# Will this change to a Trainium2 kernel pass its check?

The kernel runs 3 model parts in a row (fnetb, mingru, cerebras) on the 8 cores of one Trainium2 chip. It is written with Tile and Bass and kept as a source tree under src/, which a build step joins into one file. The check builds it, runs it in the instruction-level simulator with the race detector on, and compares the outputs with a reference. The source before the change passes.

## The change

~~~diff
--- a/src/common/arena.py
+++ b/src/common/arena.py
@@ -14,7 +14,7 @@
 BANK_BYTES = 2048
 BANKS = {
     "time": (0, 1), "mix": (2, 3, 4), "width": (5, 6),
-    "columns": (7, 2, 3), "rows": (0, 1), "heads": (6,), "place": (2,),
+    "columns": (7,), "rows": (0, 1), "heads": (6,), "place": (2,),
     "turn": (4, 5, 2, 3), "keys": (6, 7, 0, 1),
     "up": (0, 1, 2, 3), "gate": (0, 1), "update": (2, 3),
     "ends": (4, 5),
--- a/src/common/consts.py
+++ b/src/common/consts.py
@@ -2,24 +2,22 @@
 from concourse import bass
 from concourse.masks import make_identity
 from src.common.env import BF16, CORES, F32, P
-from src.common.vectors import COLUMNS, CUTS, EARLY_ROWS, ROWS, count, load_vectors
+from src.common.vectors import COLUMNS, EARLY_ROWS, ROWS, column, load_vectors
 NOT_BEFORE = 8
 PLAN = {
     "ident": ("const", 0, [P], BF16),
     "ident32": ("const", 256, [P], F32),
     "ones": ("const", 768, [P], BF16),
-    "place_row": ("const", 1024, [NOT_BEFORE], F32),
-    "columns_0": ("const", 1088, [count(COLUMNS[: CUTS[1]])], F32),
-    "columns_1": ("const", 1184, [count(COLUMNS[CUTS[1] : CUTS[2]])], F32),
-    "columns_2": ("const", 1280, [count(COLUMNS[CUTS[2] :])], F32),
+    "columns": ("const", 1024, [COLUMNS], F32),
     "rows": ("const", 1536, [sum(n for _, n in ROWS)], BF16),
+    "place_row": ("const", 7488, [NOT_BEFORE], F32),
     "minus_half": ("const", 7520, [1], F32),
     "place_short": ("const", 7552, [NOT_BEFORE], BF16),
     "place": ("const", 7584, [NOT_BEFORE], F32),
-    "own_column": ("const", 1056, [8], BF16),
-    "column_rows_0": ("act", 6144, [P * count(COLUMNS[: CUTS[1]])], BF16),
-    "column_rows_1": ("val", 36864, [P * count(COLUMNS[CUTS[1] : CUTS[2]])], BF16),
-    "column_rows_2": ("wb", 16384, [P * count(COLUMNS[CUTS[2] :])], BF16),
+    "own_column": ("const", 7616, [8], BF16),
+    "narrow": ("act", 6144, [6 * P], BF16),
+    "wide": ("act", 7680, [12 * P], BF16),
+    "by_block": ("wb", 16384, [12 * P], BF16),
     "heads": ("act", 29440, [P], BF16),
     "zeros": ("zero", 0, [192], BF16),
     "early_rows": ("wb", 30208, [sum(n for _, n in EARLY_ROWS)], BF16),
@@ -46,15 +44,13 @@
         self.zeros = arena.take("const.zeros")
         nc.gpsimd.memset(self.zeros[:], 0.0)
     def column(self, name, block=0, n=1):
-        columns, first, size = self.vectors.where[name]
-        assert block + n <= size
-        return columns[:, first + block : first + block + n]
-    def tile_of(self, name):
-        return self.vectors.where[name][0]
+        return column(self.vectors, name, block, n)
     def row(self, name, first=0, n=None):
-        rows, start, size = self.vectors.where[name]
+        rows, start, size = self.vectors.rows[name]
         n = size - first if n is None else n
         return rows[:, start + first : start + first + n]
+    def tile_of(self, name):
+        return self.vectors.rows[name][0] if name in self.vectors.rows else self.vectors.columns
     def number(self, engine):
         if engine not in self.numbers:
             self.numbers[engine] = engine.partition_id()
--- a/src/common/vectors.py
+++ b/src/common/vectors.py
@@ -1,58 +1,66 @@
 from types import SimpleNamespace
 from src.common.env import ACT, BF16, P
 from src.common.products import every
-COLUMNS = (
-    ("fnetb_g_a0", 6), ("fnetb_b_a0", 6), ("fnetb_b_m0up", 12),
-    ("mingru_g_a", 6), ("mingru_b_u", 6), ("mingru_b_f", 6), ("mingru_g_m", 6),
-    ("cerebras_g_a", 12), ("cerebras_b_a", 12),
-    ("cerebras_g_m", 12), ("cerebras_b_m", 12), ("cerebras_b_up", 6),
-)
-BY_BLOCK = ("cerebras_g_a", "cerebras_b_a")
+PACKS = {
+    "narrow": (6, 8, ("fnetb_g_a0", "fnetb_b_a0", "mingru_g_a", "mingru_b_u", "mingru_b_f", "mingru_g_m", "cerebras_b_up")),
+    "wide": (12, 4, ("fnetb_b_m0up", "cerebras_g_m", "cerebras_b_m")),
+    "by_block": (12, 2, ("cerebras_g_a", "cerebras_b_a")),
+}
+COLUMNS = sum(blocks * pitch for blocks, pitch, _ in PACKS.values())
 ROWS = (
     ("fnetb_b_m0down", 768), ("mingru_b_o", 768), ("cerebras_b_o", 192), ("cerebras_b_v", 384), ("cerebras_b_down", 192),
 )
 HEADS = ("cerebras_b_q", "cerebras_b_k")
 EARLY_ROWS = (("fnetb_g_b0", 768), ("fnetb_b_b0", 768))
-CUTS = (0, 3, 7, len(COLUMNS))
-def count(columns):
-    return sum(n for _, n in columns)
 def load_vectors(env, engine):
     ins, take = env.ins, env.arena.take
-    where, loads, tiles = {}, [], []
-    wide = [(name, n * P) for name, n in COLUMNS]
-    parts = [(f"const.column_rows_{i}", wide[CUTS[i] : CUTS[i + 1]]) for i in range(3)]
-    for tile, names in (("const.early_rows", EARLY_ROWS), *parts, ("const.rows", ROWS)):
-        tile = take(tile, parts=1)
-        tiles.append(tile)
+    rows, packs, loads = {}, {}, []
+    as_row = lambda name: ins[name].rearrange("(o n) -> o n", o=1)
+    for pack, (_, _, names) in PACKS.items():
+        packs[pack] = take(f"const.{pack}", parts=len(names))
+        loads += [(packs[pack][i : i + 1, :], as_row(name)) for i, name in enumerate(names)]
+    tiles = [take("const.early_rows", parts=1), take("const.rows", parts=1)]
+    for tile, names in zip(tiles, (EARLY_ROWS, ROWS)):
         at = 0
         for name, n in names:
-            loads.append((tile[:, at : at + n], ins[name].rearrange("(o n) -> o n", o=1)))
-            where[name] = (tile, at, n)
+            loads.append((tile[:, at : at + n], as_row(name)))
+            rows[name] = (tile, at, n)
             at += n
     heads = take("const.heads", parts=6)
     loads += [(heads[3 * i : 3 * i + 3, :], ins[name].rearrange("(h e) -> h e", e=P)) for i, name in enumerate(HEADS)]
     sem = env.tc.alloc_semaphore("vectors")
-    with env.tc.tile_critical(done={(sem, 16 * len(loads)): [tile[:] for tile in (*tiles, heads)]}):
+    with env.tc.tile_critical(done={(sem, 16 * len(loads)): [tile[:] for tile in (*packs.values(), *tiles, heads)]}):
         for out, in_ in loads:
             engine.dma_start(out=out, in_=in_).then_inc(sem, 16)
-    return SimpleNamespace(where=where, heads=heads, waiting=[])
-def spread_columns(env, part):
+    return SimpleNamespace(rows=rows, packs=packs, heads=heads, columns=None, sums=None)
+def spread_columns(env):
     v = env.consts.vectors
-    first, last = CUTS[part : part + 2]
-    sums = env.arena.bank("columns", part, [count(COLUMNS[first:last])])
-    tile = env.arena.take(f"const.columns_{part}")
-    v.waiting.append((tile, sums))
+    v.sums = env.arena.bank("columns", 0, [COLUMNS], BF16)
     at = 0
-    for name, n in COLUMNS[first:last]:
-        row, begin, size = v.where[name]
-        for k in range(n):
-            block = slice(k * P, (k + 1) * P) if name in BY_BLOCK else every(n, k, 0, size)
-            env.nc.tensor.matmul(sums[:, at + k : at + k + 1], row[:, begin:][:, block], env.consts.ones[:, :1], start=True, stop=True)
-        v.where[name] = (tile, at, n)
-        at += n
+    for name, (blocks, pitch, names) in PACKS.items():
+        n = len(names)
+        for k in range(blocks):
+            block = slice(k * P, (k + 1) * P) if name == "by_block" else every(blocks, k)
+            first = at + k * pitch
+            env.nc.tensor.transpose(v.sums[:, first : first + n], v.packs[name][:, block], env.consts.ident[:n, :n])
+        at += blocks * pitch
 def keep_columns(env):
-    tile, sums = env.consts.vectors.waiting.pop(0)
-    env.nc.vector.tensor_copy(tile[:], sums[:])
+    v = env.consts.vectors
+    v.columns = env.arena.take("const.columns")
+    at = 0
+    for blocks, pitch, names in PACKS.values():
+        out, source = (t[:, at : at + blocks * pitch].rearrange("p (k r) -> p k r", r=pitch)[:, :, : len(names)] for t in (v.columns, v.sums))
+        env.nc.vector.tensor_copy(out, source)
+        at += blocks * pitch
+def column(vectors, name, block, n):
+    at = 0
+    for blocks, pitch, names in PACKS.values():
+        if name in names:
+            assert block + n <= blocks
+            first = at + block * pitch + names.index(name)
+            return vectors.columns[:, first : first + (n - 1) * pitch + 1 : pitch]
+        at += blocks * pitch
+    raise KeyError(name)
 def turn_heads(env):
     turned = env.arena.bank("heads", 0, [2, 3], dtype=BF16)
     env.nc.tensor.transpose(turned[:].rearrange("p v h -> p (v h)"), env.consts.vectors.heads[:], env.consts.ident[:6, :6])
--- a/src/fnetb/norm_a.py
+++ b/src/fnetb/norm_a.py
@@ -10,8 +10,7 @@
     port = env.exchange.begin(x1=x1[OTHER][:], theirs=theirs[:], h=h[:, OTHER, :])
     moments, rstd = mean_and_rstd(env, x, EPS)
     center(env, [normed[:, c * CHUNK : (c + 1) * CHUNK] for c in range(2)], x, moments, rstd)
-    for _ in range(2):
-        keep_columns(env)
+    keep_columns(env)
     outs = [x1[OWN][:, m * P : (m + 1) * P] for m in range(BLOCKS)]
     turn_out(env, normed[:], outs, "fnetb_g_a0", "fnetb_b_a0")
     port.go(port.swap("x1", x1[OWN][:]))
--- a/src/fnetb/norm_b.py
+++ b/src/fnetb/norm_b.py
@@ -1,7 +1,6 @@
 from src.common.env import ALU
 from src.common.halves import add_halves
 from src.common.norms import mean_and_rstd
-from src.common.vectors import keep_columns
 from src.fnetb.config import CHUNK, EPS
 def norm_b(env):
     nc = env.nc
@@ -11,6 +10,5 @@
     moments, rstd = mean_and_rstd(env, [total[:, c * CHUNK : (c + 1) * CHUNK] for c in range(2)], EPS)
     nc.vector.scalar_tensor_tensor(total[:], total[:], moments[:, 0:1], gain[:], ALU.subtract, ALU.mult)
     nc.vector.scalar_tensor_tensor(y[:], total[:], rstd[:], bias[:], ALU.mult, ALU.add)
-    keep_columns(env)
     env.put(y0=y)
 
--- a/src/mingru/recurrence.py
+++ b/src/mingru/recurrence.py
@@ -24,16 +24,17 @@
     for c in range(INNER_BLOCKS):
         gate, update = project(env, w_f, c, slot, "gate"), project(env, w_u, c, slot, "update")
         k, f, b_u = keep[:, c, slot, :], runs[:, 1, c, slot, :], consts.column("mingru_b_u", c)
-        nc.scalar.activation(k, gate[:], ACT.Tanh, bias=bias[:, c : c + 1], scale=0.5)
         if c % 2:
+            nc.scalar.activation(k, gate[:], ACT.Tanh, bias=bias[:, c : c + 1], scale=0.5)
             nc.gpsimd.tensor_scalar(f, k, -0.5, 0.5, ALU.mult, ALU.add)
             nc.gpsimd.tensor_scalar(k, k, 0.5, 0.5, ALU.mult, ALU.add)
             nc.vector.scalar_tensor_tensor(f, update[:], b_u, f, ALU.add, ALU.mult)
         else:
             rest = take("mingru.rest", (c // 2 + slot) % 2)
+            nc.scalar.activation(rest[:], gate[:], ACT.Tanh, bias=bias[:, c : c + 1], scale=0.5)
+            nc.scalar.activation(k, rest[:], ACT.Copy, bias=0.5, scale=0.5)
             nc.scalar.activation(f, update[:], ACT.Identity, bias=b_u)
-            nc.gpsimd.tensor_scalar(rest[:], k, -0.5, 0.5, ALU.mult, ALU.add)
-            nc.gpsimd.tensor_scalar(k, k, 0.5, 0.5, ALU.mult, ALU.add)
+            nc.gpsimd.tensor_scalar(rest[:], rest[:], -0.5, 0.5, ALU.mult, ALU.add)
             nc.gpsimd.tensor_tensor(f, f, rest[:], ALU.mult)
         if c:
             scans(c - 1)
--- a/src/schedule.py
+++ b/src/schedule.py
@@ -64,9 +64,8 @@
     ("c.load", keys_in(2, 4)),
     ("m.load", mingru_loads.load_gate),
     ("c.load", keys_in(4, 7)),
-    ("f.columns", lambda env: spread_columns(env, 0)),
-    ("f.columns", lambda env: spread_columns(env, 1)),
-    ("warm", warm(4, 1)),
+    ("f.columns", spread_columns),
+    ("warm", warm(16, 1)),
     ("f.norm_a", fnetb_norm_a),
     ("table", table(ACT.Gelu_apprx_tanh)),
     ("f.up", fnetb_up),
@@ -74,12 +73,12 @@
     ("f.rows", fnetb_loads.spread_rows),
     ("m.place", lambda env: env.consts.spread_place()),
     ("table", table(ACT.Silu)),
-    ("f.columns", lambda env: spread_columns(env, 2)),
+    ("c.keys", keys_turned(0, "aa")),
     ("m.load", mingru_loads.load_up_and_down),
     ("c.load", values_in(5, 9)),
     ("f.norm_b", norm_b),
     ("m.place", lambda env: env.consts.keep_place()),
-    ("m.norm_a", lambda env: mingru_norm_a(env, keys_turned(0, "aa"))),
+    ("m.norm_a", lambda env: mingru_norm_a(env, keys_turned(2, "aa"))),
     ("m.scans", lambda env: scans(env, OWN)),
     ("m.begin", begin_out),
     ("m.scans", lambda env: scans(env, OTHER)),
@@ -88,7 +87,7 @@
     ("m.side", lambda env: side_branch(env, 2, 6)),
     ("m.weigh", weigh_scans),
     ("c.bias", cerebras_loads.pick_biases),
-    ("c.keys", keys_turned(2, "aaa")),
+    ("c.keys", keys_turned(4, "aaaa")),
     ("m.start", start_states),
     ("c.load", keys_in(7, 8)),
     ("c.load", cerebras_loads.load_q),
@@ -96,8 +95,8 @@
     ("m.finish", finish_scans),
     ("m.out", out_proj),
     ("hold", hold("m.theirs")),
-    ("c.keys", keys_turned(5, "aada")),
-    ("m.norm_m", lambda env: mingru_norm_m(env, keys_turned(9, "aaa"), warm(24, 1))),
+    ("c.keys", keys_turned(8, "aa")),
+    ("m.norm_m", lambda env: mingru_norm_m(env, keys_turned(10, "aaa"), warm(24, 1))),
     ("c.load", keys_in(8, 12)),
     ("c.load", values_in(0, 5)),
     ("c.load", values_in(9, 11)),
@@ -108,10 +107,10 @@
     ("m.down", mingru_down),
     ("c.clear", lambda env: clear_weights(env, 0)),
     ("c.clear", clear_slots),
-    ("c.keys", keys_turned(12, "aadaada")),
+    ("c.keys", keys_turned(13, "aaaa")),
     ("c.load", values_in(11, 12)),
     ("c.hand_over", hand_over),
-    ("c.keys", keys_turned(19, "adada")),
+    ("c.keys", keys_turned(17, "adadada")),
     ("warm", warm(24)),
     ("c.norm_a", cerebras_norm_a),
     ("hold", hold("x")),
~~~

## Review

The diff moves the banks of "columns" to bank 7 alone and places new tiles narrow, wide, by_block and columns by region and offset. This look at src/common/arena.py, the file of the first hunk, asks how take, bank and parts place a tile, and what happens when two tiles share bytes or a bank.

~~~text
$ cat -n src/common/arena.py | sed -n '1,80p'
1	from math import prod
2	from concourse import bass
3	from src.common.env import BF16, F32, P
4	ZONES = {
5	    "const": (0, 8192),
6	    "key": (8192, 49152),
7	    "val": (57344, 49152),
8	    "wa": (106496, 36864),
9	    "wb": (143360, 36864),
10	    "act": (180224, 30720),
11	    "zero": (210944, 384),
12	}
13	SIZE = {BF16: 2, F32: 4}
14	BANK_BYTES = 2048
15	BANKS = {
16	    "time": (0, 1), "mix": (2, 3, 4), "width": (5, 6),
17	    "columns": (7, 2, 3), "rows": (0, 1), "heads": (6,), "place": (2,),
18	    "turn": (4, 5, 2, 3), "keys": (6, 7, 0, 1),
19	    "up": (0, 1, 2, 3), "gate": (0, 1), "update": (2, 3),
20	    "ends": (4, 5),
21	    "other": (2, 3), "own": (4, 5),
22	    "query": (0, 1), "key": (4, 5), "new": (6, 7), "scores": (2, 3), "value": (0, 1), "weights": (4, 5),
23	    "attended": (0, 1), "mixed": (6, 7), "out": (0,), "down": (4, 5, 6), "sum": (0,), "bias": (7,), "warm": (7, 1),
24	}
25	class Arena:
26	    def __init__(self, tc, stack, plans):
27	        self.sbuf = stack.enter_context(tc.tile_pool(name="arena", bufs=1))
28	        self.psum = stack.enter_context(tc.tile_pool(name="banks", bufs=1, space=bass.MemoryType.PSUM))
29	        self.small_pool = stack.enter_context(tc.tile_pool(name="small", bufs=2))
30	        self.plan = {f"{layer}.{name}": spec for layer, plan in plans.items() for name, spec in plan.items()}
31	        for name, (zone, at, shape, dtype, *copies) in self.plan.items():
32	            need = prod(shape) * SIZE[dtype] * (copies[0] if copies else 1)
33	            assert at % 32 == 0 and at + need <= ZONES[zone][1], f"{name} does not fit in zone {zone}: {at} + {need}"
34	        self.serial = 0
35	    def label(self, name):
36	        self.serial += 1
37	        return f"{name.replace('.', '_')}_{self.serial}"
38	    def take(self, name, copy=0, parts=P):
39	        zone, at, shape, dtype, *copies = self.plan[name]
40	        assert copy < (copies[0] if copies else 1)
41	        offset = ZONES[zone][0] + at + copy * prod(shape) * SIZE[dtype]
42	        label = self.label(name)
43	        return self.sbuf.tile([parts, *shape], dtype, name=label, tag=label, offset=offset)
44	    def take_all(self, name):
45	        return [self.take(name, i) for i in range(self.plan[name][4])]
46	    def bank(self, purpose, turn=0, shape=(512,), dtype=F32, parts=P):
47	        assert prod(shape) * SIZE[dtype] <= BANK_BYTES
48	        label = self.label(f"ps_{purpose}")
49	        bank = BANKS[purpose][turn % len(BANKS[purpose])]
50	        return self.psum.tile([parts, *shape], dtype, name=label, tag=label, offset=bank * BANK_BYTES)
51	    def small(self, tag, shape, dtype=F32, parts=P):
52	        return self.small_pool.tile([parts, *shape], dtype, name=tag, tag=tag)
~~~

Arena lines 38-43 place a tile by zone and offset under a fresh tag, with no overlap check; lines 46-50 do the same for banks. COLUMNS gives 48+48+24=120 floats, 480 bytes from 1024. This grep asks which plan entries of src/ lie in zones const, act, wb and key.

~~~text
$ grep -rnE '\("(const|act|wb|key)", ' src
src/common/consts.py:8:    "ident": ("const", 0, [P], BF16),
src/common/consts.py:9:    "ident32": ("const", 256, [P], F32),
src/common/consts.py:10:    "ones": ("const", 768, [P], BF16),
src/common/consts.py:11:    "place_row": ("const", 1024, [NOT_BEFORE], F32),
src/common/consts.py:12:    "columns_0": ("const", 1088, [count(COLUMNS[: CUTS[1]])], F32),
src/common/consts.py:13:    "columns_1": ("const", 1184, [count(COLUMNS[CUTS[1] : CUTS[2]])], F32),
src/common/consts.py:14:    "columns_2": ("const", 1280, [count(COLUMNS[CUTS[2] :])], F32),
src/common/consts.py:15:    "rows": ("const", 1536, [sum(n for _, n in ROWS)], BF16),
src/common/consts.py:16:    "minus_half": ("const", 7520, [1], F32),
src/common/consts.py:17:    "place_short": ("const", 7552, [NOT_BEFORE], BF16),
src/common/consts.py:18:    "place": ("const", 7584, [NOT_BEFORE], F32),
src/common/consts.py:19:    "own_column": ("const", 1056, [8], BF16),
src/common/consts.py:20:    "column_rows_0": ("act", 6144, [P * count(COLUMNS[: CUTS[1]])], BF16),
src/common/consts.py:22:    "column_rows_2": ("wb", 16384, [P * count(COLUMNS[CUTS[2] :])], BF16),
src/common/consts.py:23:    "heads": ("act", 29440, [P], BF16),
src/common/consts.py:25:    "early_rows": ("wb", 30208, [sum(n for _, n in EARLY_ROWS)], BF16),
src/fnetb/plan.py:4:    "x": ("key", 0, [2, WIDTH], BF16, 4),
src/fnetb/plan.py:5:    "width": ("key", 12288, [2, 2, WIDTH], BF16, 3),
src/fnetb/plan.py:6:    "time": ("key", 30720, [2, TOKENS], BF16),
src/fnetb/plan.py:7:    "turned_time": ("key", 34816, [TIME_BLOCKS, 256], BF16),
src/fnetb/plan.py:8:    "x_own": ("key", 38912, [WIDTH], BF16),
src/fnetb/plan.py:9:    "mixed": ("key", 40448, [BLOCKS, 256], BF16),
src/fnetb/plan.py:12:    "normed": ("act", 0, [WIDTH], BF16),
src/fnetb/plan.py:13:    "x1": ("act", 3072, [WIDTH], BF16, 2),
src/fnetb/plan.py:14:    "hidden": ("act", 6144, [HIDDEN_BLOCKS, 128], BF16, 2),
src/fnetb/plan.py:15:    "mine": ("act", 12288, [WIDTH], BF16),
src/fnetb/plan.py:16:    "theirs": ("act", 15360, [WIDTH], BF16),
src/fnetb/plan.py:17:    "sum": ("act", 18432, [WIDTH], F32),
src/fnetb/plan.py:18:    "gain": ("act", 24576, [WIDTH], BF16),
src/fnetb/plan.py:19:    "bias": ("act", 26112, [WIDTH], BF16),
src/fnetb/plan.py:20:    "y": ("act", 27648, [WIDTH], BF16),
src/mingru/plan.py:9:    "w_gate": ("wb", 0, [3, HALF_HIDDEN], BF16, BLOCKS // 3),
src/mingru/plan.py:10:    "w_up": ("wb", 12288, [3, HALF_HIDDEN], BF16, BLOCKS // 3),
src/mingru/plan.py:11:    "w_down": ("wb", 24576, [4, WIDTH], BF16, HIDDEN_BLOCKS // 4),
src/mingru/plan.py:17:    "ends": ("const", 7648, [2, INNER_BLOCKS, 2], F32),
src/mingru/plan.py:18:    "factors": ("const", 7744, [INNER_BLOCKS, 8], F32),
src/mingru/plan.py:19:    "fold": ("const", 7936, [INNER_BLOCKS, 8], F32),
src/mingru/plan.py:20:    "start": ("const", 8128, [2, INNER_BLOCKS], F32),
src/mingru/plan.py:21:    "all_ends": ("act", 3072, [4, 128], F32),
src/mingru/plan.py:22:    "ends_rows": ("act", 5120, [128], F32),
(84 lines in all)
~~~

Arena lines 17-23 list banks: "keys" and "columns" both use bank 7, and "turn" uses 4, 5, 2, 3. This look at src/schedule.py, changed by the diff in its keys_turned ranges, asks what order of steps stands around f.columns, f.norm_a, f.norm_b and the c.keys steps.

~~~text
$ cat -n src/schedule.py | sed -n '36,115p'
36	from src.mingru.out_proj import out_proj
37	from src.mingru.recurrence import finish_scans, side_branch, weigh_scans
38	def keys_in(first, last):
39	    return lambda env: load_keys(env, range(first, last))
40	def keys_turned(first, engines):
41	    return lambda env: turn_keys(env, range(first, first + len(engines)), engines)
42	def values_in(first, last):
43	    return lambda env: load_values(env, range(first, last))
44	def hold(mark):
45	    return lambda env: env.stream.hold(mark)
46	def depth(loads):
47	    return lambda env: env.stream.shorten(loads)
48	def table(function):
49	    return lambda env: load_table(env, function)
50	def warm(products, turn=0):
51	    return lambda env: warm_up(env, products, turn)
52	STAGES = (
53	    ("f.load", fnetb_loads.load_transform),
54	    ("short", lambda env: env.stream.shorten()),
55	    ("f.load", fnetb_loads.load_up),
56	    ("f.load", fnetb_loads.load_down),
57	    ("m.load", mingru_loads.load_gates),
58	    ("warm", warm(36)),
59	    ("f.turn", turn_time),
60	    ("f.mix_time", mix_time),
61	    ("f.mix_width", mix_width),
62	    ("c.load", keys_in(0, 2)),
63	    ("m.load", mingru_loads.load_side_and_out),
64	    ("c.load", keys_in(2, 4)),
65	    ("m.load", mingru_loads.load_gate),
66	    ("c.load", keys_in(4, 7)),
67	    ("f.columns", lambda env: spread_columns(env, 0)),
68	    ("f.columns", lambda env: spread_columns(env, 1)),
69	    ("warm", warm(4, 1)),
70	    ("f.norm_a", fnetb_norm_a),
71	    ("table", table(ACT.Gelu_apprx_tanh)),
72	    ("f.up", fnetb_up),
73	    ("f.down", fnetb_down),
74	    ("f.rows", fnetb_loads.spread_rows),
75	    ("m.place", lambda env: env.consts.spread_place()),
76	    ("table", table(ACT.Silu)),
77	    ("f.columns", lambda env: spread_columns(env, 2)),
78	    ("m.load", mingru_loads.load_up_and_down),
79	    ("c.load", values_in(5, 9)),
80	    ("f.norm_b", norm_b),
81	    ("m.place", lambda env: env.consts.keep_place()),
82	    ("m.norm_a", lambda env: mingru_norm_a(env, keys_turned(0, "aa"))),
83	    ("m.scans", lambda env: scans(env, OWN)),
84	    ("m.begin", begin_out),
85	    ("m.scans", lambda env: scans(env, OTHER)),
86	    ("m.side", lambda env: side_branch(env, 0, 2)),
87	    ("m.ends", send_ends),
88	    ("m.side", lambda env: side_branch(env, 2, 6)),
89	    ("m.weigh", weigh_scans),
90	    ("c.bias", cerebras_loads.pick_biases),
91	    ("c.keys", keys_turned(2, "aaa")),
92	    ("m.start", start_states),
93	    ("c.load", keys_in(7, 8)),
94	    ("c.load", cerebras_loads.load_q),
95	    ("c.load", cerebras_loads.load_kv),
96	    ("m.finish", finish_scans),
97	    ("m.out", out_proj),
98	    ("hold", hold("m.theirs")),
99	    ("c.keys", keys_turned(5, "aada")),
100	    ("m.norm_m", lambda env: mingru_norm_m(env, keys_turned(9, "aaa"), warm(24, 1))),
101	    ("c.load", keys_in(8, 12)),
102	    ("c.load", values_in(0, 5)),
103	    ("c.load", values_in(9, 11)),
104	    ("m.begin", begin_down),
105	    ("m.gate_up", gate_up),
106	    ("c.clear", clear_query),
107	    ("c.clear", lambda env: clear_weights(env, 1)),
108	    ("m.down", mingru_down),
109	    ("c.clear", lambda env: clear_weights(env, 0)),
110	    ("c.clear", clear_slots),
111	    ("c.keys", keys_turned(12, "aadaada")),
112	    ("c.load", values_in(11, 12)),
113	    ("c.hand_over", hand_over),
114	    ("c.keys", keys_turned(19, "adada")),
115	    ("warm", warm(24)),
~~~

The zone listing shows fnetb hidden at act 6144 over narrow and wide, w_up of mingru over by_block, and mingru ends at const 7648 above own_column; schedule.py lines 40-41 show that keys_turned calls turn_keys. This grep asks where turn_keys, load_keys and the users of column, tile_of and place_row stand.

~~~text
$ grep -rnE 'turn_keys|load_keys|def every|\.column\(|tile_of|keep_columns|\.waiting|vectors\.where|own_column|place_row' src
src/schedule.py:6:from src.cerebras.cache import load_keys, load_values, turn_keys
src/schedule.py:39:    return lambda env: load_keys(env, range(first, last))
src/schedule.py:41:    return lambda env: turn_keys(env, range(first, first + len(engines)), engines)
src/common/products.py:1:def every(n, i, first=0, last=None):
src/common/consts.py:11:    "place_row": ("const", 1024, [NOT_BEFORE], F32),
src/common/consts.py:19:    "own_column": ("const", 1056, [8], BF16),
src/common/consts.py:38:        self.own_column = arena.take("const.own_column")
src/common/consts.py:39:        nc.vector.reduce_max(self.own_column[:], self.ident32[:].rearrange("p (i s) -> p s i", s=8), axis=env.axis_x)
src/common/consts.py:49:        columns, first, size = self.vectors.where[name]
src/common/consts.py:52:    def tile_of(self, name):
src/common/consts.py:53:        return self.vectors.where[name][0]
src/common/consts.py:55:        rows, start, size = self.vectors.where[name]
src/common/consts.py:69:        self.place_row = env.arena.take("const.place_row", parts=1)
src/common/consts.py:71:        with env.tc.tile_critical(done={(sem, 32): [self.place_row[:], self.x_own[:]]}):
src/common/consts.py:73:            env.nc.scalar.dma_start(out=self.place_row[:], in_=table[bass.ds(number, 1), :]).then_inc(sem, 16)
src/common/consts.py:77:        nc.vector.tensor_copy(short[:], self.place_row[:])
src/common/vectors.py:44:    v.waiting.append((tile, sums))
src/common/vectors.py:53:def keep_columns(env):
src/common/vectors.py:54:    tile, sums = env.consts.vectors.waiting.pop(0)
src/fnetb/down.py:15:                                 [x1[OWN], c.ident, c.ones, c.tile_of("fnetb_b_m0down")]))
src/fnetb/norm_a.py:5:from src.common.vectors import keep_columns
src/fnetb/norm_a.py:14:        keep_columns(env)
src/fnetb/up.py:12:            steps.append((pairs, hidden[slot][:, f, :], c.column("fnetb_b_m0up", f)))
src/fnetb/up.py:13:    tiles = uses(read=[*w_up.tiles, *x1], written=hidden, biases=[c.tile_of("fnetb_b_m0up")])
src/fnetb/norm_b.py:4:from src.common.vectors import keep_columns
src/fnetb/norm_b.py:14:    keep_columns(env)
src/mingru/recurrence.py:17:        nc.vector.tensor_scalar(bias[:], consts.column("mingru_b_f", 0, INNER_BLOCKS), FORGET_BIAS, 0.5, ALU.add, ALU.mult)
src/mingru/recurrence.py:26:        k, f, b_u = keep[:, c, slot, :], runs[:, 1, c, slot, :], consts.column("mingru_b_u", c)
src/mingru/out_proj.py:21:                            [y0, consts.ident, consts.ones, consts.tile_of("mingru_b_o")], mark="m.theirs")
src/cerebras/norm_a.py:12:        done = nc.vector.tensor_scalar(h[:, 0, m, :], columns[:, m % 6, :], c.column("cerebras_g_a", m),
src/cerebras/norm_a.py:13:                                       c.column("cerebras_b_a", m), ALU.mult, ALU.add)
src/cerebras/hand_over.py:14:    nc, normed, own = env.nc, env.arena.take("cerebras.normed"), env.arena.take("cerebras.own_columns")
src/cerebras/plan.py:24:    "own_columns": ("act", 21504, [HALF_WIDTH // 128, 128], BF16),
src/cerebras/up.py:10:        steps.append((pairs, hidden[:, f, :], c.column("cerebras_b_up", f)))
src/cerebras/up.py:11:    tiles = uses(read=[*w_up.tiles, h], written=[hidden], biases=[c.tile_of("cerebras_b_up")])
src/cerebras/cache.py:24:def load_keys(env, chunks):
src/cerebras/cache.py:37:def turn_keys(env, groups, engines):
src/cerebras/softmax.py:30:    mask = env.consts.own_column[:].unsqueeze(1).broadcast_to([P, 8 * n, 8])
~~~

The grep puts turn_keys at src/common's neighbour src/cerebras/cache.py line 37 and load_keys at line 24; no reader of column before keep_columns is visible yet. This look asks which slots the chunks of load_keys use, where turn_keys writes, and which order one group needs from another.

~~~text
$ cat -n src/cerebras/cache.py | sed -n '1,64p'
1	from concourse import bass
2	from src.common.env import ACT
3	from src.common.turns import turn_blocks
4	OCTETS = 2
5	FULL = 8
6	KEY_CHUNKS = (8, 4)
7	RAW = [("raw_key", 0), ("raw_key", 1), ("raw_key", 2), ("raw_key", 3), ("raw_val", 0), ("raw_val", 1), ("raw_val", 2),
8	       ("raw_key", 0), ("raw_wa", 0), ("raw_wa", 1), ("raw_wa", 2), ("raw_wa", 3)]
9	def one_head(env, source, shared):
10	    parity = env.consts.parity(env.nc.sync)
11	    if shared:
12	        return source[bass.ds(parity * 64, 64), 1:2, :, :].rearrange("n o t e -> (n o) t e")
13	    return source[:, bass.ds(parity * 2, 1), :, :].rearrange("n o t e -> (n o) t e")
14	def load_values(env, chunks):
15	    n = 8 * OCTETS
16	    for chunk in chunks:
17	        tile = env.arena.take("cerebras.values", chunk)
18	        env.live.setdefault("values", {})[chunk] = tile
19	        shared = chunk >= FULL
20	        first = n * (chunk - FULL * shared)
21	        head = one_head(env, env.ins["cerebras_v_past"], shared)[first : first + n]
22	        rows = head.rearrange("(o s) (i j) e -> o i s (j e)", s=8, j=8)
23	        env.stream.load(tile, [(tile[:, o].rearrange("p j e -> p (j e)"), rows[o]) for o in range(OCTETS)])
24	def load_keys(env, chunks):
25	    for chunk in chunks:
26	        name, slot = RAW[chunk]
27	        tile = env.arena.take(f"cerebras.{name}", slot)
28	        env.live.setdefault("raw_keys", {})[chunk] = tile
29	        shared = chunk >= KEY_CHUNKS[0]
30	        head = one_head(env, env.ins["cerebras_k_past"], shared)
31	        if shared:
32	            first = 16 * (chunk - KEY_CHUNKS[0])
33	            pieces = [(tile[h * 64 : (h + 1) * 64], head[:, h * 64 + first : h * 64 + first + 16, :]) for h in range(2)]
34	        else:
35	            pieces = [(tile[:], head[:, 16 * chunk : 16 * (chunk + 1), :])]
36	        env.stream.load(tile, pieces)
37	def turn_keys(env, groups, engines):
38	    keys, raw = env.live.setdefault("keys", {}), env.get("raw_keys")
39	    for group, engine in zip(groups, engines, strict=True):
40	        chunk, half = divmod(group, 2)
41	        head = int(chunk >= KEY_CHUNKS[0])
42	        if head not in keys:
43	            keys[head] = env.arena.take(("cerebras.keys_full", "cerebras.keys_shared")[head])
44	        turned = turn_blocks(env, "keys", group, [raw[chunk][:, 8 * half + t, :] for t in range(8)])
45	        first = 8 * (group - 2 * KEY_CHUNKS[0] * head)
46	        if head:
47	            out = keys[1][:].rearrange("p n (h t) -> p h n t", h=2)[:, :, :, first : first + 8]
48	            source = turned[:].rearrange("p t (h n) -> p h n t", h=2)
49	        else:
50	            out, source = keys[0][:, :, first : first + 8], turned[:].rearrange("p t n -> p n t")
51	        env.nc.vector.tensor_copy(out, source) if engine == "d" else env.nc.scalar.activation(out, source, ACT.Copy)
~~~

The lines of turn_keys are printed; the zone listing stopped at 40 of 84 lines, before the cerebras entries. This look at src/cerebras/plan.py, printed by the last grep at line 24, asks what cerebras places in zones const, key, act and wb beside the new tiles.

~~~text
$ cat -n src/cerebras/plan.py | sed -n '1,60p'
1	from src.cerebras.config import BLOCKS, COLS, CORE_HIDDEN, HALF_WIDTH, HIDDEN_BLOCKS, WIDTH
2	from src.common.env import BF16, F32
3	STATS = 12
4	PLAN = {
5	    "keys_full": ("key", 0, [128, 128], BF16),
6	    "keys_shared": ("key", 32768, [64, 128], BF16),
7	    "raw_key": ("key", 32768, [16, 128], BF16, 4),
8	    "raw_val": ("val", 36864, [16, 128], BF16, 3),
9	    "raw_wa": ("wa", 18432, [16, 128], BF16, 4),
10	    "values": ("val", 0, [2, 8, 128], BF16, 12),
11	    "w_q": ("wa", 0, [BLOCKS, 256], BF16),
12	    "w_k": ("wa", 6144, [BLOCKS, 256], BF16),
13	    "w_v": ("wa", 12288, [BLOCKS, 256], BF16),
14	    "w_up": ("wa", 18432, [2, CORE_HIDDEN], BF16, BLOCKS // 2),
15	    "w_down": ("wa", 0, [2, WIDTH], BF16, HIDDEN_BLOCKS // 2),
16	    "spread_q": ("wb", 0, [6144], BF16),
17	    "spread_p0": ("wb", 12288, [4096], BF16),
18	    "spread_p1": ("wb", 20480, [2048], BF16),
19	    "w_o": ("wb", 24576, [BLOCKS, COLS], BF16),
20	    "head_bias": ("const", 6144, [2, 2], F32),
21	    "head_rows": ("const", 6176, [2, 128], BF16),
22	    "x": ("act", 0, [HALF_WIDTH], BF16),
23	    "columns": ("act", 12288, [HALF_WIDTH // 128, 128], BF16),
24	    "own_columns": ("act", 21504, [HALF_WIDTH // 128, 128], BF16),
25	    "normed": ("act", 23040, [HALF_WIDTH], BF16),
26	    "q": ("act", 3072, [2, 128], BF16),
27	    "k": ("act", 3584, [2, 128], BF16),
28	    "v": ("act", 4096, [2, 128], F32),
29	    "scratch": ("act", 5120, [128], F32),
30	    "h": ("act", 6144, [2, BLOCKS, 128], BF16),
31	    "weights": ("act", 22912, [8, 16, 8], BF16, 2),
32	    "mix": ("act", 14336, [2, 128], BF16),
33	    "mix_turned": ("act", 14848, [COLS], BF16),
34	    "all_mix": ("act", 15360, [8, COLS], BF16),
35	    "x2": ("act", 18432, [COLS], F32),
36	    "x2_short": ("act", 19200, [COLS + STATS], BF16),
37	    "all_x2": ("act", 19616, [8, COLS + STATS], BF16),
38	    "normed_m": ("act", 22912, [WIDTH], BF16),
39	    "h_m": ("act", 6144, [BLOCKS, 128], BF16),
40	    "hidden": ("act", 9216, [HIDDEN_BLOCKS, 128], BF16),
41	    "parts": ("act", 10752, [8, COLS], BF16),
42	    "partial": ("act", 26112, [WIDTH], BF16),
43	    "y": ("act", 3456, [COLS], BF16),
44	    "box": ("act", 19584, [8, COLS], BF16),
45	    "bias_down": ("const", 6720, [COLS], F32),
46	}
~~~

The recurrence hunk of the diff takes mingru.rest in a changed role, as the Tanh output. This look at src/mingru/plan.py, printed by the zone listing, asks the zone, shape, data type and copies of rest, keep and runs, and what else of mingru lies where the earlier turned keys may land.

~~~text
$ cat -n src/mingru/plan.py | sed -n '1,60p'
1	from src.common.env import BF16, F32
2	from src.mingru.config import BLOCKS, HALF_HIDDEN, HALF_INNER, HIDDEN_BLOCKS, INNER_BLOCKS, WIDTH
3	SCAN = [INNER_BLOCKS, 2, 128]
4	PLAN = {
5	    "w_f": ("wa", 0, [3, HALF_INNER], BF16, BLOCKS // 3),
6	    "w_u": ("wa", 9216, [3, HALF_INNER], BF16, BLOCKS // 3),
7	    "w_y": ("wa", 18432, [3, HALF_INNER], BF16, BLOCKS // 3),
8	    "w_o": ("wa", 27648, [3, WIDTH], BF16, INNER_BLOCKS // 3),
9	    "w_gate": ("wb", 0, [3, HALF_HIDDEN], BF16, BLOCKS // 3),
10	    "w_up": ("wb", 12288, [3, HALF_HIDDEN], BF16, BLOCKS // 3),
11	    "w_down": ("wb", 24576, [4, WIDTH], BF16, HIDDEN_BLOCKS // 4),
12	    "keep": ("val", 0, SCAN, F32),
13	    "runs": ("val", 6144, [2, *SCAN], F32),
14	    "rest": ("val", 18432, [128], F32, 2),
15	    "side": ("val", 0, [2, 128], BF16, INNER_BLOCKS),
16	    "trail": ("val", 3072, [INNER_BLOCKS, 128], BF16, 2),
17	    "ends": ("const", 7648, [2, INNER_BLOCKS, 2], F32),
18	    "factors": ("const", 7744, [INNER_BLOCKS, 8], F32),
19	    "fold": ("const", 7936, [INNER_BLOCKS, 8], F32),
20	    "start": ("const", 8128, [2, INNER_BLOCKS], F32),
21	    "all_ends": ("act", 3072, [4, 128], F32),
22	    "ends_rows": ("act", 5120, [128], F32),
23	    "normed": ("act", 0, [WIDTH], BF16),
24	    "h": ("act", 21504, [2, WIDTH], BF16),
25	    "mine": ("act", 12288, [WIDTH], BF16),
26	    "theirs": ("act", 15360, [WIDTH], BF16),
27	    "sum": ("act", 18432, [WIDTH], F32),
28	    "normed_m": ("act", 1536, [WIDTH], BF16),
29	    "h_m": ("act", 24576, [WIDTH], BF16, 2),
30	    "hidden": ("act", 6144, [HIDDEN_BLOCKS, 128], BF16, 2),
31	    "mine_m": ("act", 13824, [WIDTH], BF16),
32	    "theirs_m": ("act", 16896, [WIDTH], BF16),
33	    "y": ("act", 29184, [WIDTH], BF16),
34	}
~~~

cache.py lines 7 and 37-51 send group 2c to raw chunk c; in plan.py raw_val slots 0-2 share bytes with values 9-11, keys_shared covers every raw_key slot, and bias_down at const 6720 may end at place_row 7488. This grep asks who takes each bank that the regrouped keys use, and where stream, turn_blocks, turn_out and COLS are defined.

~~~text
$ grep -rnE 'bank\(|turn_blocks\(|^class |^def (turn_out|turn_blocks|uses|warm_up|add_halves|mingru_norm|norm_|pick_biases)|^COLS|ACT\.Copy|turn_heads\(' src
src/common/halves.py:6:COLS = [slice(c * CHUNK, (c + 1) * CHUNK) for c in range(2)]
src/common/halves.py:18:        bank = env.arena.bank("own", c)
src/common/halves.py:25:def add_halves(env, own, theirs, out):
src/common/arena.py:25:class Arena:
src/common/arena.py:46:    def bank(self, purpose, turn=0, shape=(512,), dtype=F32, parts=P):
src/common/stream.py:5:class Stream:
src/common/stream.py:33:class Weight:
src/common/tables.py:5:def warm_up(env, products, turn=0):
src/common/tables.py:6:    ps = env.arena.bank("warm", turn, [192])
src/common/consts.py:29:class Consts:
src/common/consts.py:78:        self.place_sums = arena.bank("place", 0, [NOT_BEFORE])
src/common/vectors.py:42:    sums = env.arena.bank("columns", part, [count(COLUMNS[first:last])])
src/common/vectors.py:56:def turn_heads(env):
src/common/vectors.py:57:    turned = env.arena.bank("heads", 0, [2, 3], dtype=BF16)
src/common/vectors.py:65:        ps = env.arena.bank(purpose, turn, [step])
src/common/vectors.py:67:        nc.scalar.activation(out[:, first : first + step], ps[:], ACT.Copy)
src/common/turns.py:4:def turn_blocks(env, purpose, turn, blocks):
src/common/turns.py:6:    turned = env.arena.bank(purpose, turn, [len(blocks), rows], BF16)
src/common/turns.py:10:def turn_out(env, row, outs, gain, bias=None):
src/common/turns.py:14:    banks = [env.arena.bank("turn", i, [(blocks + 1) // 2, P], BF16) for i in range(4)]
src/common/env.py:9:class Env:
src/common/exchange.py:12:class Exchange:
src/common/exchange.py:28:class Port:
src/common/pipeline.py:4:class Counters:
src/common/pipeline.py:13:    return [env.arena.bank(purpose, i, shape) for i in range(len(BANKS[purpose]))]
src/common/pipeline.py:50:    banks = [env.arena.bank(purpose, i) for i in range(len(sums))]
src/common/pipeline.py:59:                nc.scalar.activation(out, banks[i][:, :width], ACT.Copy).then_inc(acted, 1)
src/common/pipeline.py:69:def uses(read=(), written=(), biases=(), by_step=()):
src/common/ordering.py:5:class Marks:
src/fnetb/norm_a.py:7:def norm_a(env):
src/fnetb/norm_b.py:6:def norm_b(env):
src/fnetb/transform.py:9:        ps = turn_blocks(env, "time", i, [time[:, i, every(TIME_BLOCKS, k)] for k in range(TIME_BLOCKS)])
src/fnetb/transform.py:15:    sums = [env.arena.bank("mix", j, [2, 256]) for j in range(3)]
src/fnetb/transform.py:23:        nc.scalar.activation(mixed[:, 2 * j : 2 * j + 2, P:], sums[j][:, :, P:], ACT.Copy, scale=-1.0)
src/fnetb/transform.py:27:    outs = [env.arena.bank("width", c) for c in range(2)]
src/mingru/norm_m.py:5:def norm_m(env, *meanwhile):
src/mingru/chain.py:21:    turned = env.arena.bank("ends", 0, [P], parts=ENDS)
src/mingru/chain.py:23:    env.nc.scalar.activation(rows[:], turned[:], ACT.Copy)
src/mingru/chain.py:30:    turned = env.arena.bank("ends", 1, [2, INNER_BLOCKS, 4, 2])
src/mingru/norm_a.py:5:def norm_a(env, *meanwhile):
(63 lines in all)
~~~

The grep shows bank users for "columns", "ends", "warm" and "place", each a fresh tile; it stopped at 40 of 63 lines, so COLS of cerebras and pick_biases did not print. src/common/stream.py, listed at line 5, is read to learn on which queue key loads stand and what a load, shorten or hold waits for.

~~~text
$ cat -n src/common/stream.py | sed -n '1,60p'
1	from src.common.env import P
2	from src.common.ordering import wait_for
3	FIRST_DEPTH, DEPTH = 8, 3
4	RUN = 2048
5	class Stream:
6	    def __init__(self, env):
7	        self.env = env
8	        self.ring = [env.tc.alloc_semaphore(f"stream_{i}") for i in range(FIRST_DEPTH)]
9	        self.turn = 0
10	        self.depth, self.run = FIRST_DEPTH, None
11	        self.holder = None
12	    def shorten(self, depth=DEPTH):
13	        self.depth, self.run = depth, RUN
14	    def hold(self, mark):
15	        self.holder = self.env.marks[mark]
16	    def load(self, tile, pieces):
17	        tc, sem = self.env.tc, self.ring[self.turn % self.depth]
18	        self.turn += 1
19	        with tc.tile_critical(done={(sem, 16 * len(pieces)): [tile[:]]}):
20	            section = tc.active_crit_inst
21	            for out, in_ in pieces:
22	                self.env.nc.sync.dma_start(out=out, in_=in_, max_dma_last_dim=self.run).then_inc(sem, 16)
23	        if self.holder is not None:
24	            wait_for(self.env, section, self.holder, "the stream is held")
25	            self.holder = None
26	    def rows(self, name, source, first=0, last=None):
27	        weight = name if isinstance(name, Weight) else Weight(self.env, name)
28	        rows = self.env.ins[source].rearrange("(p k) n -> p k n", p=P)
29	        for i in range(first, len(weight.tiles) if last is None else last):
30	            at = i * weight.per
31	            self.load(weight.tiles[i], [(weight.tiles[i][:], rows[:, at : at + weight.per, :])])
32	        return weight
33	class Weight:
34	    def __init__(self, env, name):
35	        self.tiles = env.arena.take_all(name)
36	        self.per = self.tiles[0].shape[1]
37	    def __getitem__(self, k):
38	        return self.tiles[k // self.per][:, k % self.per, :]
~~~

The queue order in stream.py decides the load side. The other side is src/common/turns.py, listed by the grep at lines 4-14: this look asks which engine and tiles turn_blocks uses, and how turn_out reads gain and bias columns, now strided by the pack pitch.

~~~text
$ cat -n src/common/turns.py | sed -n '1,50p'
1	from src.common.env import ACT, ALU, BF16, P
2	from src.common.products import every
3	SHARE = {6: "dadada", 12: "dadadaddadad"}
4	def turn_blocks(env, purpose, turn, blocks):
5	    rows = blocks[0].shape[0]
6	    turned = env.arena.bank(purpose, turn, [len(blocks), rows], BF16)
7	    for i, block in enumerate(blocks):
8	        env.nc.tensor.transpose(turned[:, i, :], block, env.consts.ident[:rows, :rows])
9	    return turned
10	def turn_out(env, row, outs, gain, bias=None):
11	    nc, column = env.nc, env.consts.column
12	    blocks = len(outs)
13	    taken = {"d": 0, "a": 0}
14	    banks = [env.arena.bank("turn", i, [(blocks + 1) // 2, P], BF16) for i in range(4)]
15	    for m, (out, letter) in enumerate(zip(outs, SHARE[blocks], strict=True)):
16	        slot, turn = divmod(taken[letter], 2)
17	        taken[letter] += 1
18	        source = banks[2 * turn + (letter == "a")][:, slot, :]
19	        nc.tensor.transpose(source, row[:, every(blocks, m)], env.consts.ident[:])
20	        scale, shift = column(gain, m), column(bias, m) if bias else None
21	        if letter == "a":
22	            nc.scalar.activation(out, source, ACT.Identity, bias=shift if bias else 0.0, scale=scale)
23	        elif bias:
24	            nc.vector.tensor_scalar(out, source, scale, shift, ALU.mult, ALU.add)
25	        else:
26	            nc.vector.tensor_scalar(out, source, scale, None, ALU.mult)
~~~

turns.py lines 8 and 19-26 show turn_blocks on the PE engine and turn_out reading single columns; stream.py lines 17-25 put loads on the sync queue, in an order the diff keeps. The recurrence hunk remains: this look at src/mingru/recurrence.py asks who touches keep, runs and rest, and on which engine, around the changed lines.

~~~text
$ cat -n src/mingru/recurrence.py | sed -n '1,60p'
1	from src.common.env import ACT, ALU, P
2	from src.common.halves import OTHER, OWN
3	from src.common.pipeline import activated, uses
4	from src.common.products import accumulate, every
5	from src.mingru.config import BLOCKS, FORGET_BIAS, INNER_BLOCKS
6	LAST = P - 1
7	def project(env, weights, c, slot, purpose):
8	    h = env.get("mingru_h")
9	    ps = env.arena.bank(purpose, c, [P])
10	    accumulate(env, ps[:], [(weights[k][:, every(INNER_BLOCKS, c)], h[:, slot, k * P : (k + 1) * P]) for k in range(BLOCKS)])
11	    return ps
12	def local_scans(env, slot):
13	    nc, take, consts = env.nc, env.arena.take, env.consts
14	    w_f, w_u = env.get("mingru_w_f", "mingru_w_u")
15	    if slot == OWN:
16	        bias = env.arena.small("half_bias", [INNER_BLOCKS])
17	        nc.vector.tensor_scalar(bias[:], consts.column("mingru_b_f", 0, INNER_BLOCKS), FORGET_BIAS, 0.5, ALU.add, ALU.mult)
18	        env.put(keep=take("mingru.keep"), runs=take("mingru.runs"), half_bias=bias)
19	    keep, runs, bias = env.get("keep", "runs", "half_bias")
20	    def scans(c):
21	        k, p, f = keep[:, c, slot, :], runs[:, 0, c, slot, :], runs[:, 1, c, slot, :]
22	        nc.vector.tensor_tensor_scan(p, k, k, 1.0, ALU.mult, ALU.bypass)
23	        nc.vector.tensor_tensor_scan(f, k, f, 0.0, ALU.mult, ALU.add)
24	    for c in range(INNER_BLOCKS):
25	        gate, update = project(env, w_f, c, slot, "gate"), project(env, w_u, c, slot, "update")
26	        k, f, b_u = keep[:, c, slot, :], runs[:, 1, c, slot, :], consts.column("mingru_b_u", c)
27	        nc.scalar.activation(k, gate[:], ACT.Tanh, bias=bias[:, c : c + 1], scale=0.5)
28	        if c % 2:
29	            nc.gpsimd.tensor_scalar(f, k, -0.5, 0.5, ALU.mult, ALU.add)
30	            nc.gpsimd.tensor_scalar(k, k, 0.5, 0.5, ALU.mult, ALU.add)
31	            nc.vector.scalar_tensor_tensor(f, update[:], b_u, f, ALU.add, ALU.mult)
32	        else:
33	            rest = take("mingru.rest", (c // 2 + slot) % 2)
34	            nc.scalar.activation(f, update[:], ACT.Identity, bias=b_u)
35	            nc.gpsimd.tensor_scalar(rest[:], k, -0.5, 0.5, ALU.mult, ALU.add)
36	            nc.gpsimd.tensor_scalar(k, k, 0.5, 0.5, ALU.mult, ALU.add)
37	            nc.gpsimd.tensor_tensor(f, f, rest[:], ALU.mult)
38	        if c:
39	            scans(c - 1)
40	    scans(INNER_BLOCKS - 1)
41	def side_branch(env, first, last):
42	    w_y, h, side = *env.get("mingru_w_y", "mingru_h"), env.live.setdefault("side", {})
43	    steps = []
44	    for c in range(first, last):
45	        side[c] = env.arena.take("mingru.side", c)
46	        pairs = [(w_y[k][:, every(INNER_BLOCKS, c)], h[:, :, k * P : (k + 1) * P]) for k in range(BLOCKS)]
47	        steps.append((pairs, side[c][:], 0.0))
48	    tiles = uses(read=[*w_y.tiles, h], by_step=[side[c] for c in range(first, last)])
49	    activated(env, "up", [2, P], steps, ACT.Silu, tiles)
50	def weigh_scans(env):
51	    side, runs = env.get("side", "runs")
52	    for c in range(INNER_BLOCKS):
53	        for kind in range(2):
54	            env.nc.vector.tensor_tensor(runs[:, kind, c], runs[:, kind, c], side[c][:], ALU.mult)
55	def finish_scans(env):
56	    runs, start = env.get("runs", "start")
57	    trail = env.arena.take_all("mingru.trail")
58	    for slot in (OTHER, OWN):
59	        for c in range(INNER_BLOCKS):
60	            env.nc.vector.scalar_tensor_tensor(trail[slot][:, c, :], runs[:, 0, c, slot, :], start[:, slot, c : c + 1],
~~~

Line 23 of src/fnetb/transform.py, printed earlier, uses ACT.Copy with a scale but no bias, while the diff adds bias=0.5. This grep in lib/concourse asks how an activation with Copy treats a float bias, and whether a transpose restricts data type or offset.

~~~text
$ grep -rnE 'ActivationFunctionType\.Copy|def transpose|transpose.*(align|dtype|assert)|is_transpose.*(assert|dtype)' lib/concourse
(library or docs, not printed)
~~~

recurrence.py lines 24-40 answer who touches keep, runs and rest: ACT, Pool and DVE through Arena tiles. The grep in lib/concourse settled neither Copy with bias nor transpose alignment, so both stay open. No offset, bank or key order that was read makes a hazard fire. Does the changed kernel pass its check?

## Verdict

1. The change replaces three column-row tiles, spread by matmuls with ones, by three packs transposed into one PSUM bank, regroups key turns, and moves part of the gate work to ACT.
2. SBUF: narrow and wide end at act 6144+1536+3072=10752, inside old column_rows_0 (to 12288); by_block ends at wb 16384+3072=19456, inside old column_rows_2. columns ends at const 1024+480=1504, before rows at 1536. own_column ends at 7616+16=7632, before ends at 7648. bias_down likely ends at place_row 7488; cerebras COLS was not read.
3. Keys: groups 0-1, 2-3, 4-7, 8-9, 10-12, 13-16, 17-23 cover 24. Heaviest risk: a raw slot needed for its next tile before its turn. cache.py lines 7-8: chunk 7 reuses the slot of chunk 0, loaded after groups 0-1. Values 9 and 10 cover chunks 4 and 5, loaded after groups 8-11; value 11 covers chunk 6, loaded after 13. keys_shared is taken at group 16, after 15. Closed by the schedule and plan lines.
4. Banks: columns keeps bank 7 until norm_a; warm(16, 1) takes bank 1; the first keys take 6 and 7 later. Bank 7 for group 5 is likely tracked by Tile.
5. stream.py: the sync load order is unchanged, and key loads precede their turns.
6. rest is two F32 copies, program-ordered; k is still 0.5*tanh+0.5. Copy with bias, transpose alignment and unwritten pitch cells remain open, likely harmless.

Forecast: passes.

## The check

~~~text
tile_stack_fnetb_mingru_cerebras.py: 50 modules, 1647 lines
Relative error of output 0 in the simulator: 3.581e-03
Relative error of output 1 in the simulator: 6.007e-03
Relative error of output 2 in the simulator: 7.168e-03
1 passed
~~~

## What the pass rests on

The run answered that the changed kernel passes, with relative errors of 3.581e-03 to 7.168e-03. This grep in docs/ asks where Tile's pages say how a new tile at an overlapping offset waits for an older one, and when that older one is released.

~~~text
$ grep -rnE 'overlap|releas|offset=' docs
(library or docs, not printed)
~~~

This second grep, in lib/concourse/tile.py, asks where that file handles a release, a slot wait, or a read of a tile that has already been released.

~~~text
$ grep -rnE '(release|slot|potentially conflicting).*(tile|overlap|read|wait)' lib/concourse/tile.py
(library or docs, not printed)
~~~

The docs grep pointed to lines 48-61 of docs/trainium-docs/programming-models/02-tile.md, where a first write waits for earlier tiles on the same bytes. This read asks what follows when the older tile is used after the newer one was written.

~~~text
$ cat -n docs/trainium-docs/programming-models/02-tile.md | sed -n '44,80p'
(library or docs, not printed)
~~~

Line 48 of 02-tile.md says that tiles placed with offset= may overlap, and that the first write of a tile is held back until the tiles written before it on those bytes have been used for the last time. keys_shared and the four raw_key slots share key bytes 32768-49152. Does the build refuse the kernel when groups 17 to 23 stand before groups 13 to 16?

keys_shared lies on the raw_key slots. Chunk 7 in slot 0 is read by groups 14 and 15. With 17 first, its ACT copy into keys_shared waits for those PE transposes. On the PE engine, group 21 stands ahead of them and needs bank 7, which group 17's waiting ACT copy still has to read, because 17 % 4 and 21 % 4 both give index 1. ACT and PE then wait on each other, so Tile's scheduler should refuse the build with a deadlock.

~~~diff
--- a/src/schedule.py
+++ b/src/schedule.py
@@ -107,10 +107,10 @@
     ("m.down", mingru_down),
     ("c.clear", lambda env: clear_weights(env, 0)),
     ("c.clear", clear_slots),
-    ("c.keys", keys_turned(13, "aaaa")),
+    ("c.keys", keys_turned(17, "adadada")),
     ("c.load", values_in(11, 12)),
     ("c.hand_over", hand_over),
-    ("c.keys", keys_turned(17, "adadada")),
+    ("c.keys", keys_turned(13, "aaaa")),
     ("warm", warm(24)),
     ("c.norm_a", cerebras_norm_a),
     ("hold", hold("x")),
~~~

The build should stop with a deadlock from Tile's scheduler: the first write of keys_shared on ACT waits for the raw key of chunk 7, while PE waits for bank 7 at group 21. No core should run.

~~~text
tile_stack_fnetb_mingru_cerebras.py: 50 modules, 1647 lines
E   concourse.bass_interp.DeadlockException: Deadlock detected!
E   Tile cerebras_values_232_3415 (needed by I-5738, InstRemoteWaitInc from src/common/stream.py:19) is waiting for a slot of tag 'cerebras_values_232' (without tag= or offset=, a tile's tag is its name) of pool 'arena' (bufs=1); live tiles on the bytes of that tag's free slots: cerebras_raw_val_55_477.
E   Tile cerebras_keys_shared_224_3343 (needed by I-3353, InstActivation from src/cerebras/cache.py:51) is waiting for a slot of tag 'cerebras_keys_shared_224' (without tag= or offset=, a tile's tag is its name) of pool 'arena' (bufs=1); live tiles on the bytes of that tag's free slots: cerebras_raw_key_172_2177.
E   Tile ps_keys_229_3384 (needed by I-3385, InstMatmult from src/common/turns.py:8) is waiting for a slot of tag 'ps_keys_229' (without tag= or offset=, a tile's tag is its name) of pool 'banks' (bufs=1); live tiles on the bytes of that tag's free slots: ps_keys_225_3344.
E   If tiles on the same bytes must be live at the same time, give one of them other bytes, for example with offset= or a larger ring window.
Core 0 deadlocked waiting for tile slot cerebras_values_232_3415 (space=SB, bytes=524288, tag=Some("cerebras_values_232_arena_95")) in I-5738
Core 0 deadlocked waiting for tile slot cerebras_keys_shared_224_3343 (space=SB, bytes=2097152, tag=Some("cerebras_keys_shared_224_arena_95")) in I-3353
Core 0 deadlocked waiting for tile slot ps_keys_229_3384 (space=PSUM, bytes=262144, tag=Some("ps_keys_229_banks_98")) in I-3385
Core 0 deadlocked waiting for tile slot cerebras_keys_shared_224_3343 (space=SB, bytes=2097152, tag=Some("cerebras_keys_shared_224_arena_95")) in I-3363
(cores stuck: [0]; every core's waits and its program are in check.log)
1 failed
~~~

## Why

In src/cerebras/cache.py groups 14 and 15 read chunk 7, whose raw_key slot shares bytes with keys_shared (src/cerebras/plan.py). The changed src/schedule.py, like the source before it, turns both before group 16, keys_shared's first writer, and the check passed. With groups 17 to 23 moved ahead of 13 to 16, Tile's scheduler stopped the build: ACT's copy into keys_shared waited for a live raw_key tile, and a PE transpose for ps_keys_229, whose bytes ps_keys_225 still held. By label order these are the banks of groups 21 and 17; groups 14 and 15 stood later on PE. A load of values also waited, for raw_val_55. No run isolates the column packs or the gate change. In these runs, turning groups 14 and 15 before the first write of keys_shared held; moving groups 17 to 23 ahead of them deadlocked the build.

Read before the verdict: src/common/arena.py:1-80, src/schedule.py:36-115, src/cerebras/cache.py:1-64, src/cerebras/plan.py:1-60, src/mingru/plan.py:1-60, src/common/stream.py:1-60, src/common/turns.py:1-50, src/mingru/recurrence.py:1-60.
